# Will this change to a Trainium2 kernel pass its check?

The kernel runs 3 model parts in a row (pe, gru, lumina) on the 8 cores of one Trainium2 chip. It is written with Tile and Bass and kept as a source tree under src/, which a build step joins into one file. The check builds it, runs it in the instruction-level simulator with the race detector on, and compares the outputs with a reference. The source before the change passes.

## The change

~~~diff
--- a/src/lumina/attention.py
+++ b/src/lumina/attention.py
@@ -1,46 +1,20 @@
 from concourse import mybir
 from src.common import attend
-from src.lumina import config as c
 AF = mybir.ActivationFunctionType
 def heads(t):
     r = t["lrope"]
-    return ((r[0:64, 0, :], r[0:64, 1, :], 0, 0), (r[64:128, 0, :], r[64:128, 1, :], 64, 0), (r[0:64, 2, :], t["lk2"][:, :], 0, 1))
-def score(nc, a, t, s, u, hs):
-    s.ro.wait(nc.tensor, 1 if hs[0] == 0 else 3)
-    s.vs.wait(nc.tensor, 2 if u else 0)
-    for h in hs:
-        q, keys, _, _ = heads(t)[h]
-        last = nc.tensor.matmul(a.bank(3 * u + h, 256), lhsT=q[:, 128 * u : 128 * u + 128], rhs=keys, start=True, stop=True)
-    s.s.up(last)
-def maxima(nc, a, t, s, u, hs, n):
-    s.s.wait(nc.vector, n + 1)
-    for h in hs:
-        with nc.allow_low_precision("a maximum rounded to bfloat16 is subtracted from every key alike"):
-            s.nm.up(nc.vector.tensor_reduce(out=t["lnmx"][:, u, h : h + 1], in_=a.bank(3 * u + h, 256), axis=attend.AX.X, op=attend.ALU.max, negate=True))
-def turn_maxima(nc, a, t, k, s):
-    s.nm.wait(nc.tensor, 6)
-    s.ro.wait(nc.tensor, 3)
+    return (r[0:64, 0, :], r[0:64, 1, :]), (r[64:128, 0, :], r[64:128, 1, :]), (r[0:64, 2, :], t["lk2"][:, :])
+def scores(nc, a, t, s, h):
+    s.ro.wait(nc.tensor, 1 if h < 2 else 3)
+    q, keys = heads(t)[h]
     for u in range(2):
-        for h, (_, _, p, slot) in enumerate(heads(t)):
-            last = nc.tensor.transpose(a.bank_bf(6, 128, rows=slice(p, p + 1), at=256 * slot + 128 * u), t["lnmx"][:, u, h : h + 1], k.ident)
-    s.nt.up(last)
-def store_maxima(nc, a, t, s):
-    s.nt.wait(nc.vector, 1)
-    nc.vector.tensor_copy(t["lnmT"][0:1, :, :].rearrange("p n q -> p (n q)"), a.bank_bf(6, 512, rows=slice(0, 1)))
-    s.mt.up(nc.vector.tensor_copy(t["lnmT"][64:65, 0, :], a.bank_bf(6, 256, rows=slice(64, 65))))
-def scores(nc, a, t, s, h):
-    q, keys, p, slot = heads(t)[h]
-    for u in range(2):
-        nc.tensor.matmul(a.bank(h, 256, at=256 * u), lhsT=keys[:, 128 * u : 128 * u + 128], rhs=q, start=u == 0, stop=False, skip_group_check=True)
-    s.mt.wait(nc.tensor, 1)
-    neg = t["lnmT"][p : p + 1, slot, :].unsqueeze(1).broadcast_to([1, 2, 256])
-    last = nc.tensor.matmul(a.bank(h).rearrange("p (u q) -> p u q", u=2), lhsT=t["ones"][p : p + 1, :], rhs=neg, start=False, stop=True, skip_group_check=True)
+        last = nc.tensor.matmul(a.bank(h, 256, at=256 * u), lhsT=keys[:, 128 * u : 128 * u + 128], rhs=q, start=True, stop=True)
     if h:
         s.st2.up(last)
 def exponentials(nc, a, t, s, i):
     s.st2.wait(nc.scalar, i + 1)
     src, hs = (a.bank(0, 1024), slice(0, 2)) if i == 0 else (a.bank(2), slice(2, 3))
-    s.ex.up(nc.scalar.activation(t["lP"][:, hs, :, :].rearrange("p h u q -> p (h u q)"), src, AF.Exp, scale=c.SCALE))
+    s.ex.up(nc.scalar.activation(t["lP"][:, hs, :, :].rearrange("p h u q -> p (h u q)"), src, AF.Exp, bias=t["lsb"][:, 1:2], scale=t["lsb"][:, 0:1]))
 def weigh(nc, a, t, s, h):
     s.ex.wait(nc.tensor, 1 if h < 2 else 2)
     s.vs.wait(nc.tensor, 2)
--- /dev/null
+++ b/src/lumina/attention_true_max.py
@@ -0,0 +1,34 @@
+from concourse import mybir
+from src.common import attend
+from src.lumina import config as c
+from src.lumina.attention import OUT, heads
+AF = mybir.ActivationFunctionType
+def load_flag(nc, t):
+    return nc.values_load(t["lflag"][0:1, 0:1], min_val=0, max_val=1)
+def again(tc, a, t, k, flag):
+    with tc.If(flag != 0, preferred_fallthrough_block=False):
+        for h in range(3):
+            head(tc.nc, a, t, k, h)
+def head(nc, a, t, k, h):
+    q, keys = heads(t)[h]
+    for u in range(2):
+        ps = a.bank(0, 256)
+        nc.tensor.matmul(ps, lhsT=q[:, 128 * u : 128 * u + 128], rhs=keys, start=True, stop=True)
+        with nc.allow_low_precision("a maximum rounded to bfloat16 is subtracted from every key alike"):
+            nc.vector.tensor_reduce(out=t["lnmx"][:, 0:1], in_=ps, axis=attend.AX.X, op=attend.ALU.max, negate=True)
+        row = a.bank_bf(1, 128, rows=slice(0, 1))
+        nc.tensor.transpose(row, t["lnmx"][:, 0:1], k.ident)
+        nc.vector.tensor_copy(t["lnmT"][0:1, 128 * u : 128 * u + 128], row)
+    for u in range(2):
+        ps = a.bank(2, 256)
+        nc.tensor.matmul(ps, lhsT=keys[:, 128 * u : 128 * u + 128], rhs=q, start=True, stop=False)
+        nc.tensor.matmul(ps, lhsT=t["ones"][0:1, :], rhs=t["lnmT"][0:1, :], start=False, stop=True)
+        nc.scalar.activation(t["lP"][:, h, u, :], ps, AF.Exp, scale=c.SCALE)
+    bank, at, out, sums, slot = OUT[h]
+    for u in range(2):
+        v = (0, 64, 192)[h]
+        nc.tensor.matmul(a.bank(bank, 256, at=at), lhsT=t["lV"][:, u, v : v + 128], rhs=t["lP"][:, h, u, :], start=u == 0, stop=u == 1)
+    rc = t["lrc"][out, slot, :]
+    nc.vector.reciprocal(rc, a.bank(bank, 256, rows=sums, at=at))
+    attend.weigh(nc, t["lsend"][out, slot, :, :].rearrange("p r i -> p (r i)"), a.bank(bank, 256, rows=out, at=at), rc)
+
--- /dev/null
+++ b/src/lumina/bound.py
@@ -0,0 +1,27 @@
+from concourse import mybir
+from src.lumina import config as c
+ALU = mybir.AluOpType
+AX = mybir.AxisListType
+PER_SQUARE = c.SCALE * c.HEAD / 2 * (1 + 1 / 64)
+LIMIT = 21.5 / PER_SQUARE
+def squares(nc, t, s, stream, tk):
+    v = nc.vector
+    for ticket in tk["lg"]:
+        stream.need(v, ticket)
+    g = t["lgp"]
+    s.lq.wait(v, s.lq.up(v.tensor_tensor(out=g[:, :], in0=g[:, :], in1=g[:, :], op=ALU.mult)))
+    with nc.allow_low_precision("a bound, with a margin of 1/64"):
+        s.lq.wait(v, s.lq.up(v.tensor_reduce(out=t["lgs"][:, 0:2], in_=g[:, :].rearrange("p (h d) -> p h d", h=2), axis=AX.X, op=ALU.max)))
+        s.ls.up(v.tensor_tensor(out=t["lgs"][:, 2:3], in0=t["lgs"][:, 0:1], in1=t["lgs"][:, 1:2], op=ALU.add))
+def spread(nc, a, t, s):
+    s.ls.wait(nc.tensor, 1)
+    s.lp.up(nc.tensor.matmul(a.bank(3, 1, at=120), lhsT=t["ones"][0:1, :], rhs=t["lgs"][:, 2:3], start=True, stop=True))
+def store(nc, a, t, s):
+    v, sb = nc.vector, t["lsb"]
+    s.lp.wait(v, 1)
+    s.lb.wait(v, s.lb.up(v.tensor_copy(sb[:, 2:3], a.bank(3, 1, at=120))))
+    s.lb.wait(v, s.lb.up(v.tensor_scalar(sb[:, 3:4], sb[:, 2:3], LIMIT, None, ALU.is_le)))
+    s.lb.up(v.tensor_scalar(sb[:, 0:1], sb[:, 3:4], c.SCALE, None, ALU.mult))
+    s.lb.up(v.scalar_tensor_tensor(sb[:, 1:2], sb[:, 2:3], -PER_SQUARE, sb[:, 3:4], ALU.mult, ALU.mult))
+    s.lf2.up(v.tensor_scalar(t["lflag"][:, :], sb[0:1, 2:3], LIMIT, None, ALU.is_gt))
+
--- a/src/lumina/load.py
+++ b/src/lumina/load.py
@@ -14,6 +14,7 @@
         k["lqkv"].append(stream.load(sp, t["lwraw"][:, :, 192 * m : 192 * m + 192], ins[name].rearrange("(c p) n -> p c n", p=128)))
     k["lg"] = [stream.load(sp, t["lgrow"][row : row + 1, 64 * j : 64 * j + 64], ins[f"lumina_g_{x}n"][:].partition_broadcast(1))
                for row, halves in enumerate(("qq", "kk", "qk")) for j, x in enumerate(halves)]
+    k["lg"] += [stream.load(sp, t["lgp"][:, 64 * j : 64 * j + 64], ins[f"lumina_g_{x}n"][:].partition_broadcast(1)) for j, x in enumerate("qk")]
     k["lcs"] = [x for j, name in enumerate(("lumina_cos", "lumina_sin")) for x in rope.load(stream, sp, ins[name], t["lcs"], j, ((0, 2),))]
     return k
 def mlp_down(nc, t, ins, stream):
--- a/src/lumina/plan.py
+++ b/src/lumina/plan.py
@@ -1,4 +1,4 @@
-from src.common.arena import BF, F32
+from src.common.arena import BF, F32, I32
 EARLY = {
     "w_mod": ("A", 0, (128, 12, 1152), BF),
     "modv": ("D", 14336, (65, 384), F32),
@@ -20,6 +20,10 @@
     "lraw": ("D", 4000, (128, 12), F32),
     "lmv": ("D", 4064, (128, 4), F32),
     "lbv": ("D", 64512, (1, 192), BF),
+    "lgp": ("D", 64896, (1, 128), BF),
+    "lgs": ("D", 65152, (1, 4), BF),
+    "lsb": ("D", 2944, (128, 4), F32),
+    "lflag": ("D", 2976, (1, 1), I32),
     "lwqkv": ("D", 31744, (128, 6, 576), BF),
 }
 PLAN = {
@@ -48,8 +52,8 @@
     "lV": ("B", 16256, (128, 2, 320), BF),
     "lP": ("B", 17536, (128, 3, 2, 256), BF),
     "lln": ("B", 59392, (128, 768), F32),
-    "lnmx": ("B", 20640, (128, 2, 4), BF),
-    "lnmT": ("B", 20672, (128, 2, 256), BF),
+    "lnmx": ("B", 20640, (128, 4), BF),
+    "lnmT": ("B", 20672, (128, 256), BF),
     "lrc": ("B", 21696, (128, 3, 256), F32),
     "lsend": ("B", 24768, (128, 2, 8, 32), BF),
     "lrecv": ("B", 25792, (128, 2, 8, 32), BF),
--- a/src/lumina/sections.py
+++ b/src/lumina/sections.py
@@ -3,7 +3,7 @@
 from src.lumina import attention, ln, mlp, proj, qkv
 def attend(tc, a, t, k, stream, tk):
     nc = tc.nc
-    s = Sems(tc, "la", own="sd fin", pe="pj pv ms s nt st2 po", act="q0 lr rs ex ln rc", dve="h2 on vs sq qg tt ro nm mt")
+    s = Sems(tc, "la", own="sd fin", pe="pj pv ms st2 po", act="q0 lr rs ex ln rc", dve="h2 on vs sq qg tt ro")
     done = {}
     a.used.clear()
     with tc.tile_critical(name="lumina_attention", done=done):
@@ -13,9 +13,6 @@
             qkv.values(nc, a, t, s, u)
         qkv.means_and_turns(nc, a, t, k, s, (0, 1))
         qkv.means_and_turns(nc, a, t, k, s, (2,))
-        for u, hs in ((0, (0, 1)), (1, (0, 1)), (0, (2,)), (1, (2,))):
-            attention.score(nc, a, t, s, u, hs)
-        attention.turn_maxima(nc, a, t, k, s)
         for h in range(3):
             attention.scores(nc, a, t, s, h)
         for h in range(3):
@@ -39,9 +36,6 @@
             qkv.store_values(nc, a, t, s, u)
         qkv.turn(nc, a, t, s, (0, 1))
         qkv.turn(nc, a, t, s, (2,))
-        for n, (u, hs) in enumerate(((0, (0, 1)), (1, (0, 1)), (0, (2,)), (1, (2,)))):
-            attention.maxima(nc, a, t, s, u, hs, n)
-        attention.store_maxima(nc, a, t, s)
         attention.divide(nc, a, t, s)
         close(nc, a, s, done, "dve act pe", [(s.sd, ["lsend"])])
 def project(tc, a, t, k, stream, tk):
--- a/src/pe/mlp_section.py
+++ b/src/pe/mlp_section.py
@@ -1,12 +1,12 @@
 from src.common.sems import Sems, close
 from src.gru import drive
 from src.gru import load as gru_load
-from src.lumina import fold, mod, tables
+from src.lumina import bound, fold, mod, tables
 from src.lumina import load as l_load
 from src.pe import mlp
 def section(tc, a, t, k, ins, stream, tk, every):
     nc = tc.nc
-    s = Sems(tc, "pm", own="ge y fin", pe="mt gt bt lt up dn", act="ld", dve="mc bs lf lw lc fy se")
+    s = Sems(tc, "pm", own="ge y fin", pe="mt gt bt lt lp up dn", act="ld", dve="mc bs lf lw lc fy se lq ls lb lf2")
     done = {}
     a.used.clear()
     with tc.tile_critical(name="pe_mlp", done=done):
@@ -24,10 +24,11 @@
             if m == 20:
                 tables.transpose(nc, a, t, k, s)
                 fold.head_vectors(nc, a, t, k, s, stream, tk)
+                bound.spread(nc, a, t, s)
                 mod.columns(nc, a, t, k, s, stream, row)
             if m == 24:
                 fold.biases(nc, a, t, s, stream, tk)
-        for sem in (s.lc, s.mc, s.bs):
+        for sem in (s.lc, s.mc, s.bs, s.lf2):
             sem.wait(nc.tensor, 1)
         for n in range(2):
             mlp.down_g(nc, a, t, s, stream, tk, n)
@@ -35,9 +36,11 @@
             mlp.gelu(nc, a, t, s, m)
             if m == 14:
                 tables.duplicate(nc, t, s, stream, tk)
+        bound.squares(nc, t, s, stream, tk)
         tables.store(nc, a, t, s)
         mod.store_columns(nc, a, t, s)
         fold.store(nc, a, t, s)
+        bound.store(nc, a, t, s)
         fold.projections(nc, t, s, stream, tk)
         drive.selectors(nc, t, k, s)
         for n in range(2):
--- a/src/schedule.py
+++ b/src/schedule.py
@@ -6,6 +6,7 @@
 from src.gru import out as gru_out
 from src.gru import section as gru_section
 from src.gru.plan import PLAN as GRU_PLAN
+from src.lumina import attention_true_max as l_true_max
 from src.lumina import mod, sections
 from src.lumina import out as l_out
 from src.lumina.plan import EARLY as LUMINA_EARLY
@@ -42,8 +43,11 @@
                     body=lambda: gru_section.section(tc, a, t, k, ins, stream, tk, every))
     tc.no_sync_barrier()
     to_first(tc, pe_out.sends_e(t, y0[1]) + gru_out.sends(t, y1), [y0[1][:, :], y1[:, :]], "y1")
-    sections.attend(tc, a, t, k, stream, tk)
-    exchange.scatter(tc, [(t["lrecv"][:, :, :, :], t["lsend"][:, :, :, :])], "R p n S i -> S p n R i")
+    flag = l_true_max.load_flag(nc, t)
+    def before_heads():
+        sections.attend(tc, a, t, k, stream, tk)
+        l_true_max.again(tc, a, t, k, flag)
+    exchange.scatter(tc, [(t["lrecv"][:, :, :, :], t["lsend"][:, :, :, :])], "R p n S i -> S p n R i", before_heads)
     sections.project(tc, a, t, k, stream, tk)
     arrived = exchange.gather(tc, t["lh2_all"][:, :, :, :], t["lh2_own"][:, :, :], "R p q i -> S p R q i")
     for store in (*pe_out.store(nc, y0, outs[0], pid == 0), nc.sync.dma_start(out=outs[1][:, :], in_=y1[:, :], cond=pid == 0)):
~~~

## Review

Nothing has been printed yet besides the change itself, which removes the row maxima from the attention section and adds a bound with a conditional second pass. In src/lumina/plan.py, which region, offset and size does each Lumina tile take, and which lie beside the new lgp, lgs, lsb and lflag?

~~~text
$ cat -n src/lumina/plan.py | sed -n '1,68p'
1	from src.common.arena import BF, F32
2	EARLY = {
3	    "w_mod": ("A", 0, (128, 12, 1152), BF),
4	    "modv": ("D", 14336, (65, 384), F32),
5	    "bmod": ("D", 64512, (65, 384), BF),
6	    "lvrow": ("D", 18688, (12, 128), BF),
7	    "condb": ("D", 18944, (128, 12), BF),
8	    "lwraw": ("C", 0, (128, 12, 576), BF),
9	    "lgrow": ("C", 13824, (3, 128), BF),
10	    "lcs": ("C", 14080, (128, 2, 2, 32), BF),
11	    "lcsdup": ("C", 14336, (128, 2, 2, 128), BF),
12	    "modrow": ("C", 15360, (72, 128), F32),
13	    "cosL": ("C", 15872, (128, 256), BF),
14	    "sinL": ("D", 18944, (128, 256), BF),
15	    "modT": ("D", 15104, (128, 72), F32),
16	    "scaleT": ("D", 15392, (128, 72), F32),
17	    "modb": ("D", 15680, (128, 72), BF),
18	    "lbias": ("D", 3904, (128, 16), F32),
19	    "lgv": ("D", 3968, (128, 4), F32),
20	    "lraw": ("D", 4000, (128, 12), F32),
21	    "lmv": ("D", 4064, (128, 4), F32),
22	    "lbv": ("D", 64512, (1, 192), BF),
23	    "lwqkv": ("D", 31744, (128, 6, 576), BF),
24	}
25	PLAN = {
26	    "lw_oa": ("A", 0, (128, 8, 1536), BF),
27	    "lw_ob": ("A", 24576, (128, 4, 1536), BF),
28	    "lw_gate": ("A", 36864, (128, 12, 512), BF),
29	    "lw_up": ("A", 49152, (128, 12, 512), BF),
30	    "lw_down": ("C", 0, (128, 4, 1536), BF),
31	    "mod2": ("D", 4096, (128, 384), F32),
32	    "mod3": ("D", 5632, (128, 384), F32),
33	    "mod4": ("D", 7168, (128, 384), F32),
34	    "mod5": ("D", 8704, (128, 384), F32),
35	    "lt32": ("D", 10240, (128, 384), F32),
36	    "lxm": ("D", 11776, (128, 384), F32),
37	    "lh1": ("D", 13312, (128, 384), BF),
38	    "hn_own": ("B", 0, (128, 6, 32), BF),
39	    "hn_all": ("C", 12288, (128, 8, 6, 32), BF),
40	    "hn2": ("B", 3456, (128, 6, 256), BF),
41	    "lqg": ("B", 6528, (128, 3, 256), BF),
42	    "lsq": ("B", 8064, (128, 3, 256), BF),
43	    "lq0": ("B", 9600, (128, 3, 256), BF),
44	    "lrs": ("B", 11136, (128, 3, 256), BF),
45	    "ltmp": ("B", 12672, (128, 3, 256), BF),
46	    "lrope": ("B", 14208, (128, 3, 256), BF),
47	    "lk2": ("B", 15744, (64, 256), BF),
48	    "lV": ("B", 16256, (128, 2, 320), BF),
49	    "lP": ("B", 17536, (128, 3, 2, 256), BF),
50	    "lln": ("B", 59392, (128, 768), F32),
51	    "lnmx": ("B", 20640, (128, 2, 4), BF),
52	    "lnmT": ("B", 20672, (128, 2, 256), BF),
53	    "lrc": ("B", 21696, (128, 3, 256), F32),
54	    "lsend": ("B", 24768, (128, 2, 8, 32), BF),
55	    "lrecv": ("B", 25792, (128, 2, 8, 32), BF),
56	    "lrb": ("B", 26816, (128, 4, 32), BF),
57	    "lmodh": ("B", 27648, (128, 384), F32),
58	    "lh2": ("B", 29184, (128, 384), BF),
59	    "lh2_own": ("B", 29952, (128, 12, 32), BF),
60	    "lh2_all": ("B", 30720, (128, 8, 12, 32), BF),
61	    "lsg": ("B", 36864, (128, 4, 256), F32),
62	    "lhid": ("B", 40960, (128, 4, 256), BF),
63	    "lps0": ("B", 43008, (128, 1536), BF),
64	    "lps1": ("B", 46080, (128, 1536), BF),
65	    "lpr": ("B", 49152, (128, 2, 1536), BF),
66	    "lout": ("B", 55296, (128, 2, 1536), BF),
67	    "ly": ("B", 64512, (128, 384), BF),
68	}
~~~

The plan read puts lgv, lraw and lmv between 3968 and 4064 in D and bmod at 64512. How does the arena turn these offsets into addresses, and does it check overlap?

~~~text
$ cat -n src/common/arena.py | sed -n '1,50p'
1	from concourse import mybir
2	BF = mybir.dt.bfloat16
3	F32 = mybir.dt.float32
4	I32 = mybir.dt.int32
5	SIZE = {BF: 2, F32: 4, I32: 4}
6	REGIONS = {"A": (0, 65536), "B": (65536, 65536), "C": (131072, 16384), "D": (147456, 65344)}
7	TOTAL = 212800
8	BANK = 512
9	class Tensors(dict):
10	    def __init__(self, used):
11	        super().__init__()
12	        self.used = used
13	    def __getitem__(self, name):
14	        self.used.add(name)
15	        return super().__getitem__(name)
16	class Arena:
17	    def __init__(self, nc):
18	        self.nc = nc
19	        base = -(-nc.sbuf_base // 32) * 32
20	        self.slab = nc.alloc_sbuf_tensor("arena_slab", [128, TOTAL], mybir.dt.uint8)
21	        self.base = base
22	        self.pairs = [nc.alloc_psum_tensor(f"banks{2 * i}{2 * i + 1}", [128, 2 * BANK], F32) for i in range(4)]
23	        self.used = set()
24	        self.t = Tensors(self.used)
25	    def place(self, plan):
26	        for name, (region, offset, shape, dtype) in plan.items():
27	            start, room = REGIONS[region]
28	            size = SIZE[dtype]
29	            for n in shape[1:]:
30	                size *= n
31	            assert offset % 32 == 0 and offset + size <= room, (name, offset, size, room)
32	            assert name not in self.t, name
33	            self.t[name] = self.nc.alloc_sbuf_tensor_at(name, list(shape), dtype, offset=self.base + start + offset)
34	        return self.t
35	    def bank(self, i, cols=BANK, rows=slice(0, 128), at=0):
36	        start = BANK * (i % 2) + at
37	        assert start + cols <= 2 * BANK
38	        self.used.add(i // 2)
39	        return self.pairs[i // 2][rows, start : start + cols]
40	    def bank_bf(self, i, cols=2 * BANK, rows=slice(0, 128), at=0):
41	        return self.bank(i, cols // 2, rows, at // 2).bitcast(BF)
42	    def whole(self, *names):
43	        out = []
44	        for n in names:
45	            x = self.pairs[n] if isinstance(n, int) else dict.__getitem__(self.t, n)
46	            out.append(x[tuple(slice(None) for _ in x.shape)])
47	        return out
48	    def touched(self, *but):
49	        names = [n for n in self.used if n not in but]
50	        return self.whole(*sorted(names, key=str))
~~~

Offsets are bytes: bmod spans 64512 to 65280 (384 columns of 2 bytes), so lgp at 64896 and lgs at 65152 lie inside it on partition 0. lgp is filled by two loads added beside the lg loads. In which function of src/lumina/load.py do they stand, on which queue, and where is bmod loaded?

~~~text
$ cat -n src/lumina/load.py | sed -n '1,40p'
1	from src.common import rope
2	from src.lumina import config as c
3	def modulation(nc, t, ins, stream):
4	    sp = nc.sync
5	    k = {"cond": stream.load(sp, t["lvrow"][:, :], ins["lumina_cond"][0, :].rearrange("(c p) -> c p", p=128))}
6	    k["b_mod"] = [stream.load(sp, t["bmod"][32 * n : 32 * n + 1, :], ins["lumina_b_mod"][c.W * n : c.W * n + c.W].partition_broadcast(1)) for n in range(3)]
7	    w = ins["lumina_w_mod"].rearrange("(c p) n -> p c n", p=128)
8	    k["w_mod"] = [stream.load(sp, t["w_mod"][:, 4 * m : 4 * m + 4, :], w[:, 4 * m : 4 * m + 4, :]) for m in range(3)]
9	    return k
10	def projections(nc, t, ins, stream):
11	    sp = nc.sync
12	    k = {"lqkv": []}
13	    for m, name in enumerate(("lumina_w_q", "lumina_w_k", "lumina_w_v")):
14	        k["lqkv"].append(stream.load(sp, t["lwraw"][:, :, 192 * m : 192 * m + 192], ins[name].rearrange("(c p) n -> p c n", p=128)))
15	    k["lg"] = [stream.load(sp, t["lgrow"][row : row + 1, 64 * j : 64 * j + 64], ins[f"lumina_g_{x}n"][:].partition_broadcast(1))
16	               for row, halves in enumerate(("qq", "kk", "qk")) for j, x in enumerate(halves)]
17	    k["lcs"] = [x for j, name in enumerate(("lumina_cos", "lumina_sin")) for x in rope.load(stream, sp, ins[name], t["lcs"], j, ((0, 2),))]
18	    return k
19	def mlp_down(nc, t, ins, stream):
20	    return {"lw_down": [stream.load(nc.sync, t["lw_down"][:, :, :], ins["lumina_w_down"].rearrange("(c p) n -> p c n", p=128))]}
21	def gate_up(nc, t, ins, stream):
22	    k = {"lw_gu": []}
23	    for m in range(2):
24	        for name, src in (("lw_gate", "lumina_w_gate"), ("lw_up", "lumina_w_up")):
25	            w = ins[src].rearrange("(c p) n -> p c n", p=128)
26	            k["lw_gu"].append(stream.load(nc.sync, t[name][:, 6 * m : 6 * m + 6, :], w[:, 6 * m : 6 * m + 6, :]))
27	    return k
28	def w_o(nc, t, ins, stream):
29	    w = ins["lumina_w_o"].rearrange("(s d) n -> d s n", d=192)
30	    k = {"lw_o": [stream.load(nc.sync, t["lw_oa"][:, 4 * m : 4 * m + 4, :], w[0:128, 4 * m : 4 * m + 4, :]) for m in range(2)]}
31	    for odd in range(2):
32	        k["lw_o"].append(stream.load(nc.sync, t["lw_ob"][64 * odd : 64 * odd + 64, :, :], w[128:192, odd::2, :]))
33	    return k
34	def rows(nc, t, every, stream):
35	    k, flat = [], every.rearrange("r o f -> (r o f)")
36	    for j in range(2, 6):
37	        for g in range(4):
38	            at = c.D * j + c.W * g
39	            k.append(stream.load(nc.sync, t[f"mod{j}"][32 * g : 32 * g + 32, :], flat[at : at + c.W].partition_broadcast(32)))
40	    return {"mod_rows": k}
~~~

bmod shares bytes with lgp and lgs, so its last reader matters. Where does src/lumina/mod.py read bmod, and how does it use the banks and semaphores around mod.columns and store_columns?

~~~text
$ cat -n src/lumina/mod.py | sed -n '1,44p'
1	from concourse import mybir
2	from src.common import exchange
3	from src.common.arena import F32
4	from src.lumina import config as c
5	AF = mybir.ActivationFunctionType
6	ALU = mybir.AluOpType
7	def turn_cond(nc, a, t, k, s, stream, tk):
8	    stream.need(nc.tensor, tk["cond"])
9	    s.ct.up(nc.tensor.transpose(a.bank_bf(6, 12), t["lvrow"][:, :], k.ident[0:12, 0:12]))
10	def product(nc, a, t, s, stream, tk, chunks):
11	    s.cs.wait(nc.tensor, 1)
12	    for ch in chunks:
13	        stream.need(nc.tensor, tk["w_mod"][ch // 4])
14	        for n in range(3):
15	            last = nc.tensor.matmul(a.bank(7, c.W, rows=slice(32 * n, 32 * n + 1)), lhsT=t["condb"][:, ch : ch + 1], rhs=t["w_mod"][:, ch, c.W * n : c.W * n + c.W], start=ch == 0, stop=False)
16	    if ch == c.K - 1:
17	        s.md.up(last)
18	def silu(nc, a, t, s):
19	    s.ct.wait(nc.scalar, 1)
20	    s.cs.up(nc.scalar.activation(t["condb"][:, :], a.bank_bf(6, 12), AF.Silu))
21	def bias(nc, a, t, s, stream, tk):
22	    for n in range(3):
23	        row = slice(32 * n, 32 * n + 1)
24	        stream.need(nc.tensor, tk["b_mod"][n])
25	        last = nc.tensor.matmul(a.bank(7, c.W, rows=row), lhsT=t["ones"][row, 0:1], rhs=t["bmod"][row, :], start=False, stop=True)
26	    s.mb.up(last)
27	def store(nc, a, t, s):
28	    s.mb.wait(nc.scalar, 1)
29	    for n in range(3):
30	        row = slice(32 * n, 32 * n + 1)
31	        s.mv.up(nc.scalar.copy(t["modv"][row, :], a.bank(7, c.W, rows=row)))
32	def gather(tc, t):
33	    every = tc.nc.dram_tensor("mod_all", [8, 3, c.W], F32)
34	    exchange.gather(tc, every[:, :, :], t["modv"][0:65:32, :], "R p f -> S R p f")
35	    return every[:, :, :]
36	def columns(nc, a, t, k, s, stream, ticket):
37	    stream.need(nc.tensor, ticket)
38	    s.mt.up(nc.tensor.transpose(a.bank(3, 72), t["modrow"][:, :], k.ident32[0:72, 0:72]))
39	def store_columns(nc, a, t, s):
40	    s.mt.wait(nc.vector, 1)
41	    ps = a.bank(3, 72)
42	    nc.vector.tensor_copy(t["modT"][:, :], ps)
43	    nc.vector.tensor_copy(t["modb"][:, :], ps)
44	    s.mc.up(nc.vector.tensor_scalar(t["scaleT"][:, :], ps, 1.0, None, ALU.add))
~~~

The section that gains the bound is src/pe/mlp_section.py. In which order do the tensor, scalar and vector streams stand there, and which semaphores guard their transfers?

~~~text
$ cat -n src/pe/mlp_section.py | sed -n '1,45p'
1	from src.common.sems import Sems, close
2	from src.gru import drive
3	from src.gru import load as gru_load
4	from src.lumina import fold, mod, tables
5	from src.lumina import load as l_load
6	from src.pe import mlp
7	def section(tc, a, t, k, ins, stream, tk, every):
8	    nc = tc.nc
9	    s = Sems(tc, "pm", own="ge y fin", pe="mt gt bt lt up dn", act="ld", dve="mc bs lf lw lc fy se")
10	    done = {}
11	    a.used.clear()
12	    with tc.tile_critical(name="pe_mlp", done=done):
13	        tk |= gru_load.small(nc, t, ins, stream)
14	        row = stream.load(nc.sync, t["modrow"][:, :], every.rearrange("r o (c p) -> (r o c) p", p=128))
15	        s.up.wait(nc.sync, mlp.M // 2)
16	        tk |= gru_load.w_in(nc, t, ins, stream)
17	        s.up.wait(nc.sync, mlp.M)
18	        tk |= gru_load.weights(nc, t, ins, stream)
19	        s.lw.wait(nc.sync, 1)
20	        s.bt.wait(nc.sync, 1)
21	        tk |= l_load.mlp_down(nc, t, ins, stream)
22	        for m in range(mlp.M):
23	            mlp.up(nc, a, t, s, stream, tk, m)
24	            if m == 20:
25	                tables.transpose(nc, a, t, k, s)
26	                fold.head_vectors(nc, a, t, k, s, stream, tk)
27	                mod.columns(nc, a, t, k, s, stream, row)
28	            if m == 24:
29	                fold.biases(nc, a, t, s, stream, tk)
30	        for sem in (s.lc, s.mc, s.bs):
31	            sem.wait(nc.tensor, 1)
32	        for n in range(2):
33	            mlp.down_g(nc, a, t, s, stream, tk, n)
34	        for m in range(mlp.M):
35	            mlp.gelu(nc, a, t, s, m)
36	            if m == 14:
37	                tables.duplicate(nc, t, s, stream, tk)
38	        tables.store(nc, a, t, s)
39	        mod.store_columns(nc, a, t, s)
40	        fold.store(nc, a, t, s)
41	        fold.projections(nc, t, s, stream, tk)
42	        drive.selectors(nc, t, k, s)
43	        for n in range(2):
44	            mlp.finish(nc, a, t, s, "g", n)
45	        close(nc, a, s, done, "dve act pe", [(s.ge, ["hid", 0, 2]), (s.y, ["y_g"])], [every])
~~~

The loads pass through stream.load and bound.squares calls stream.need on the vector engine. How does src/common/stream.py count and order loads against earlier readers of the same bytes?

~~~text
$ cat -n src/common/stream.py | sed -n '1,23p'
1	DEPTH = 12
2	class Stream:
3	    def __init__(self, tc):
4	        self.tc = tc
5	        self.rings = {}
6	        self.seen = {}
7	    def load(self, queue, out, in_):
8	        key = str(queue.engine)
9	        if key not in self.rings:
10	            self.rings[key] = [0, [self.tc.alloc_semaphore(f"load_{key.split('.')[-1]}_{i}") for i in range(DEPTH)]]
11	        ring = self.rings[key]
12	        turn, sem = ring[0] // DEPTH, ring[1][ring[0] % DEPTH]
13	        if turn:
14	            queue.wait_ge(sem, 16 * turn)
15	        queue.dma_start(out=out, in_=in_).then_inc(sem, 16)
16	        ring[0] += 1
17	        return sem, 16 * (turn + 1)
18	    def need(self, engine, ticket):
19	        sem, value = ticket
20	        key = (str(engine.engine), sem.num)
21	        if value > self.seen.get(key, 0):
22	            engine.wait_ge(sem, value)
23	            self.seen[key] = value
~~~

The section's order shows bound.spread at m == 20 of the tensor loop waiting for ls, whose raise on vector is written after the loop of mlp.gelu calls. Does mlp.gelu in src/pe/mlp.py run on vector, and which bank order ties it to mlp.up?

~~~text
$ cat -n src/pe/mlp.py | sed -n '1,42p'
1	from concourse import mybir
2	from src.pe import config as c
3	from src.pe.proj import OWN, bc
4	AF = mybir.ActivationFunctionType
5	ALU = mybir.AluOpType
6	M = c.HIDDEN // 128
7	UP_BANKS = (0, 1, 4, 5)
8	LATE = 16
9	ORDER = tuple(range(LATE, M)) + tuple(range(LATE))
10	def up(nc, a, t, s, stream, tk, m):
11	    pe = nc.tensor
12	    half, at = m // 16, 128 * (m % 16)
13	    if m % 16 == 0:
14	        for ticket in tk["w_up", half]:
15	            stream.need(pe, ticket)
16	    s.ge.wait(pe, m - 3)
17	    ps = a.bank(UP_BANKS[m % 4], 160)
18	    for ch in range(c.K):
19	        last = pe.matmul(ps, lhsT=t[f"w_up{half}"][:, ch, at : at + 128], rhs=t["h2T"][:, ch, :], start=ch == 0, stop=ch == c.K - 1)
20	    s.up.up(last)
21	def gelu(nc, a, t, s, m):
22	    s.up.wait(nc.scalar, m + 1)
23	    s.ge.up(nc.scalar.activation(t["hid"][:, m, :], a.bank(UP_BANKS[m % 4], 160), AF.Gelu_apprx_tanh, bias=t["vec"][:, 16 + m : 17 + m]))
24	def down_g(nc, a, t, s, stream, tk, n):
25	    for i, m in enumerate(ORDER):
26	        s.ge.wait(nc.tensor, m + 1)
27	        stream.need(nc.tensor, tk["w_down"][m // 4])
28	        last = nc.tensor.matmul(a.bank(2 + n, rows=slice(0, 96)), lhsT=t["hid"][:, m, 0:96], rhs=t["w_down"][:, m, 512 * n : 512 * n + 512], start=i == 0, stop=i == M - 1)
29	    s.dn.up(last)
30	def down_e(nc, a, t, i):
31	    m = ORDER[i]
32	    for n in range(2):
33	        last = nc.tensor.matmul(a.bank(6, rows=slice(64 * n, 64 * n + 64)), lhsT=t["hid"][:, m, 96:160], rhs=t["w_down"][:, m, 512 * n : 512 * n + 512], start=i == 0, stop=i == M - 1)
34	    return last
35	def finish(nc, a, t, s, own, n=0):
36	    rows, cols = slice(0, OWN[own]), slice(512 * n, 512 * n + 512)
37	    if own == "g":
38	        s.dn.wait(nc.vector, n + 1)
39	    tmp = t["bb_" + own][:, cols]
40	    s.fy.up(nc.vector.tensor_tensor(out=tmp, in0=a.bank(2 + n if own == "g" else 6, rows=rows), in1=bc(t, own, 2)[:, cols], op=ALU.mult))
41	    s.fy.wait(nc.vector, s.fy.count())
42	    s.y.up(nc.vector.tensor_tensor(out=t["y_" + own][:, cols], in0=t["xb_" + own][:, cols], in1=tmp, op=ALU.add))
~~~

mlp.gelu runs on scalar, so vector does not wait there; down_g writes bank 3 for n = 1 behind the lf2 wait. In src/lumina/tables.py, on which engine do duplicate, transpose and store run, and what do they await ahead of bound.squares?

~~~text
$ cat -n src/lumina/tables.py | sed -n '1,20p'
1	from src.common import rope
2	def duplicate(nc, t, s, stream, tk):
3	    for ticket in tk["lcs"]:
4	        stream.need(nc.scalar, ticket)
5	    for j in range(2):
6	        for h in range(2):
7	            last = rope.duplicate(nc, t["lcs"], t["lcsdup"], 2, j, h)
8	    s.ld.up(last)
9	def transpose(nc, a, t, k, s):
10	    s.ld.wait(nc.tensor, 1)
11	    for j in range(2):
12	        for n in range(2):
13	            last = rope.transpose(nc, t["lcsdup"], j, n, 2, n, k.ident, a.bank(2, 256, at=256 * j))
14	    s.lt.up(last)
15	def store(nc, a, t, s):
16	    s.lt.wait(nc.vector, 1)
17	    for j, out in enumerate(("cosL", "sinL")):
18	        dst = t[out][:, :].rearrange("p (s m i) -> p s m i", s=8, m=2)
19	        last = nc.vector.tensor_copy(dst, a.bank(2, 256, at=256 * j).rearrange("p (m s i) -> p s m i", m=2, s=8))
20	    s.lc.up(last)
~~~

tables.duplicate waits on scalar and tables.store on vector for lt alone, so bound.squares has none of tables ahead of it. Where are l_load.projections, l_load.modulation, mod.bias and stream.load's bmod users called?

~~~text
$ grep -rnE 'l_load\.|lumina_load|load\.projections|mod\.(bias|store|product|gather)|\bmod\.[a-z_]+\(|bmod|b_mod' src
src/main.py:5:    vecs = {n: (MESH,) for n in ("pe_b_q", "pe_b_k", "pe_b_v", "lumina_b_mod")}
src/pe/front.py:97:        tk.update(l_load.modulation(nc, t, ins, stream))
src/pe/mlp_section.py:21:        tk |= l_load.mlp_down(nc, t, ins, stream)
src/pe/mlp_section.py:27:                mod.columns(nc, a, t, k, s, stream, row)
src/pe/mlp_section.py:39:        mod.store_columns(nc, a, t, s)
src/pe/back.py:14:        mod.turn_cond(nc, a, t, k, s, stream, tk)
src/pe/back.py:15:        mod.product(nc, a, t, s, stream, tk, range(6))
src/pe/back.py:18:        mod.product(nc, a, t, s, stream, tk, range(6, 12))
src/pe/back.py:19:        mod.bias(nc, a, t, s, stream, tk)
src/pe/back.py:22:        mod.silu(nc, a, t, s)
src/pe/back.py:25:        mod.store(nc, a, t, s)
src/pe/back.py:46:        tk |= l_load.projections(nc, t, ins, stream)
src/gru/section.py:43:        tk |= l_load.gate_up(nc, t, ins, stream)
src/gru/section.py:45:        tk |= l_load.w_o(nc, t, ins, stream)
src/gru/section.py:46:        tk |= l_load.rows(nc, t, every, stream)
src/schedule.py:37:    every = mod.gather(tc, t)
src/lumina/plan.py:5:    "bmod": ("D", 64512, (65, 384), BF),
src/lumina/mod.py:24:        stream.need(nc.tensor, tk["b_mod"][n])
src/lumina/mod.py:25:        last = nc.tensor.matmul(a.bank(7, c.W, rows=row), lhsT=t["ones"][row, 0:1], rhs=t["bmod"][row, :], start=False, stop=True)
src/lumina/load.py:6:    k["b_mod"] = [stream.load(sp, t["bmod"][32 * n : 32 * n + 1, :], ins["lumina_b_mod"][c.W * n : c.W * n + c.W].partition_broadcast(1)) for n in range(3)]
~~~

The grep puts l_load.projections at src/pe/back.py line 46 and mod.bias, the reader of bmod, at line 19 of that file. Which waits stand on the queue between them, so that lgp's load at D 64896 follows the read of bmod?

~~~text
$ cat -n src/pe/back.py | sed -n '1,51p'
1	from src.common.sems import Sems, close
2	from src.lumina import load as l_load
3	from src.lumina import mod
4	from src.pe import ln_m, load, proj
5	def section(tc, a, t, k, ins, stream, tk):
6	    nc = tc.nc
7	    s = Sems(tc, "pb", own="h2 mv fin", pe="vt ct md mb pj fm tr", act="vec cs", dve="pp px bb xa st ag fi fo hr", pool="gm ve rs xm")
8	    done = {}
9	    a.used.clear()
10	    with tc.tile_critical(name="pe_back", done=done):
11	        ln_m.vectors(nc, a, t, k, s, stream, tk)
12	        proj.project(nc, a, t, s, "g")
13	        proj.project(nc, a, t, s, "e")
14	        mod.turn_cond(nc, a, t, k, s, stream, tk)
15	        mod.product(nc, a, t, s, stream, tk, range(6))
16	        ln_m.transpose(nc, a, t, k, s, "g")
17	        ln_m.fold_mix(nc, a, t, k, s)
18	        mod.product(nc, a, t, s, stream, tk, range(6, 12))
19	        mod.bias(nc, a, t, s, stream, tk)
20	        ln_m.transpose(nc, a, t, k, s, "e")
21	        ln_m.store_vectors(nc, a, t, s)
22	        mod.silu(nc, a, t, s)
23	        for own in "ge":
24	            ln_m.store(nc, a, t, s, nc.scalar, own)
25	        mod.store(nc, a, t, s)
26	        proj.prepare(nc, t, s, stream, tk)
27	        for n in range(2):
28	            proj.add(nc, a, t, s, "g", n)
29	            ln_m.stats(nc, t, s, "g", n)
30	        ln_m.aggregate(nc, t, s, "g")
31	        proj.add(nc, a, t, s, "e")
32	        ln_m.stats(nc, t, s, "e")
33	        ln_m.aggregate(nc, t, s, "e")
34	        ln_m.normalize(nc, t, s, "g")
35	        ln_m.fold_out(nc, a, t, s)
36	        ln_m.store(nc, a, t, s, nc.vector, "g")
37	        ln_m.normalize(nc, t, s, "e")
38	        ln_m.store(nc, a, t, s, nc.vector, "e")
39	        ln_m.prepare(nc, t, s)
40	        for own in "ge":
41	            ln_m.rstd(nc, t, k, s, own)
42	        s.pj.wait(nc.gpsimd, 3)
43	        s.gm.up(nc.gpsimd.memset(t["gh0"][:, :], 0.0))
44	        ln_m.residual(nc, t, s)
45	        s.pj.wait(nc.sync, 3)
46	        tk |= l_load.projections(nc, t, ins, stream)
47	        s.md.wait(nc.sync, 1)
48	        tk["w_down"] = load.down(nc, t, ins, stream, 0) + tk["w_down"]
49	        s.gm.wait(nc.sync, 1)
50	        s.bb.wait(nc.sync, 2)
51	        close(nc, a, s, done, "dve act pe pool", [(s.mv, ["modv", 3]), (s.h2, ["h2T", 0, 2])])
~~~

Only a wait for pj at 3 stands directly ahead of l_load.projections on nc.sync at lines 45 and 46, while mod.bias at line 19 follows the two proj.project calls on tensor. Where does src/pe/proj.py raise pj, and is any raise later than mod.bias?

~~~text
$ cat -n src/pe/proj.py | sed -n '1,38p'
1	from concourse import mybir
2	from src.pe import config as c
3	ALU = mybir.AluOpType
4	OWN = {"g": 96, "e": 128}
5	def bc(t, own, j):
6	    return t["bc_" + own][0 : OWN[own], j, :]
7	def fold_scale(nc, t, s, stream, tk):
8	    s.ro.wait(nc.gpsimd, 12)
9	    stream.need(nc.gpsimd, tk["bc"][0])
10	    for ch in range(c.K):
11	        stream.need(nc.gpsimd, tk["w_o"][ch // 4])
12	        s.wo.up(nc.gpsimd.tensor_tensor(out=t["w_o"][:, ch, :], in0=t["w_o"][:, ch, :], in1=t["bc_g"][:, 0, :], op=ALU.mult))
13	def prepare(nc, t, s, stream, tk):
14	    v = nc.vector
15	    for ticket in tk["bc"] + tk["bc_e"]:
16	        stream.need(v, ticket)
17	    for i, own in enumerate("ge"):
18	        tmp, xb = t["bb_" + own][:, :], t["xb_" + own][:, :]
19	        s.pp.up(v.tensor_tensor(out=tmp, in0=bc(t, own, 0), in1=bc(t, own, 1), op=ALU.mult))
20	        s.pp.wait(v, i + 1)
21	        s.px.up(v.tensor_tensor(out=xb, in0=t["xo_" + own][:, :], in1=tmp, op=ALU.add))
22	def project(nc, a, t, s, own):
23	    if own == "g":
24	        for n in range(2):
25	            for ch in range(8):
26	                last = nc.tensor.matmul(a.bank(n, rows=slice(0, 96)), lhsT=t["recv_g"][:, ch, :], rhs=t["w_o"][:, ch, 512 * n : 512 * n + 512], start=ch == 0, stop=ch == 7)
27	            s.pj.up(last)
28	    else:
29	        for ch in range(8):
30	            for n in range(2):
31	                last = nc.tensor.matmul(a.bank(2, rows=slice(64 * n, 64 * n + 64)), lhsT=t["recv_e"][:, ch, :], rhs=t["w_o"][:, ch, 512 * n : 512 * n + 512], start=ch == 0, stop=ch == 7)
32	        s.pj.up(last)
33	def add(nc, a, t, s, own, n=0):
34	    s.pj.wait(nc.vector, n + 1 if own == "g" else 3)
35	    s.px.wait(nc.vector, 1 if own == "g" else 2)
36	    rows, cols = slice(0, OWN[own]), slice(512 * n, 512 * n + 512)
37	    xb = t["xb_" + own][:, cols]
38	    s.xa.up(nc.vector.tensor_tensor(out=xb, in0=a.bank(n if own == "g" else 2, rows=rows), in1=xb, op=ALU.add))
~~~

proj.project raises pj three times before mod.bias on tensor, with no raise after it, so the queue may load lgp over bmod row 0 before line 25 of mod.py reads it. The race on bmod needs the loads ahead of projections on nc.sync, since a ring wait could order lgp. What do the queue lines around 97 in src/pe/front.py issue and wait for before the back section starts?

~~~text
$ cat -n src/pe/front.py | sed -n '60,100p'
60	                ln_a.stats(nc, t, s, stream, tk, i)
61	            elif op == "G":
62	                ln_a.aggregate(nc, t, s, i)
63	            elif op == "N":
64	                ln_a.normalize(nc, t, s, i)
65	            elif op in "xy":
66	                qkv.square(nc, t, s, UNIT[NORM[op]](i))
67	            elif op == "X":
68	                qkv.store_norms(nc, a, t, s, 2 * i)
69	            elif op == "F":
70	                qkv.frame(nc, t, s, i)
71	            elif op == "Z":
72	                qkv.key_bound(nc, t, s)
73	            elif op == "A":
74	                ln_a.gain(nc, t, s, stream, tk)
75	            elif op == "W":
76	                ln_a.scale_weights(nc, t, s, stream, tk, nc.vector, range(3, 8))
77	            else:
78	                qkv.combine(nc, a, t, s, UNIT[op.upper()](i))
79	    def late(n):
80	        for engine, order in zip((pe, act, dve), LATE[n] if n < len(LATE) else ()):
81	            engine(order)
82	    done = {}
83	    a.used.clear()
84	    with tc.tile_critical(name="pe_front", done=done):
85	        tk.update(load.first(nc, t, ins, stream))
86	        nc.scalar.preload_act_table_set("natural_log_exp_and_others")
87	        tk.update(load.second(nc, t, ins, stream, tk))
88	        for i in range(c.TILES):
89	            ln_a.rstd(nc, t, k, s, i)
90	        pe(PE)
91	        act(ACT)
92	        dve(DVE)
93	        attention.programs(nc, a, t, k, s, late)
94	        s.vv.wait(nc.sync, 5)
95	        s.ro.wait(nc.sync, 12)
96	        tk["w_down"] = load.down(nc, t, ins, stream, 1)
97	        tk.update(l_load.modulation(nc, t, ins, stream))
98	        proj.fold_scale(nc, t, s, stream, tk)
99	        close(nc, a, s, done, "dve act pe pool")
100	    return tk
~~~

The front section issues modulation on nc.sync at line 97 as its last load and back.py puts only the pj wait on that queue ahead of projections, so lgp's ring turns lead to loads of front, not to mod.bias. Does the check report the unordered pair of mod.bias reading bmod and the load of lgp?

## Verdict

1. The change replaces row maxima with a bound, adds lgp, lgs, lsb and lflag, and passes attention to the scatter as before_heads.
2. Offsets are bytes (arena.py 25-33). bmod covers D 64512 to 65280 (384 x 2), partition 0 included. lgp covers 64896 to 65152, so both share these 256 bytes. lbv ends at 64896.
3. Reader: mod.bias (mod.py 25) takes all of bmod's row 0 on tensor, at back.py 19. Writer: projections on nc.sync, back.py 46, behind pj at 3. proj.py 27 and 32 raise pj three times, before mod.bias; the queue's wait for md (back.py 47) comes after projections.
4. A ring wait (stream.py 13-14) is for the load twelve earlier: modulation makes 7, projections 9 before lgp, so the ring waits of lgp are for w_mod loads, not for mod.bias. Nothing orders read and overwrite. Before, no load there touched bmod.
5. lgs is written in the later section.
6. Tensor waits for ls at m == 20; before raising it, vector waits in this section for the lg loads and for lq, which vector itself raises, and gelu is on scalar: no cycle. Bank 3 is guarded by lp and lf2.
7. Open: the scheduler's acceptance of before_heads in the scatter. The race in step 4 weighs most.

Forecast: data race.

## The check

~~~text
tile_stack_pe_gru_lumina.py: 49 modules, 2144 lines
E   concourse.bass_interp.WorkerRaceCondition: Worker process crashed during simulation: 1 (exit code 1), 2 (exit code 1), 3 (exit code 1), 4 (exit code 1), 5 (exit code 1), 6 (exit code 1), 7 (exit code 1), 8 (exit code 1)
E   Worker 1 raised bass_rust.RaceCondition: Single-core race (core 0)
E   WRITE(timed_kernel/lgp_190) without proper synchronization with prior op READ(timed_kernel/bmod_172) which is PE instruction #576, but this WRITE is only synchronized with PE instructions through #529. The current op is SDMA packets on HWDGE queue of SP (qSPDynamicHW) engines 0 (#58 on engine 0).
E   Prior Instruction I-1956 :  PE Matmult wait:S[load_SP_7]>=64 out=[dt.float32@banks67_set+512:[[1024, 1], [1, 384]]] in=[dt.bfloat16@timed_kernel/bmod_172_set:[[384, 1], [1, 384]], dt.bfloat16@timed_kernel/ones_161_set:[[128, 1], [1, 1]]] start_tensor_calc=False stop_tensor_calc=True tile_size=(32, 32) tile_position=(0, 0)  layer=timed_kernel
E   Current Instruction I-2073 :  SP DMACopy wait:S[load_SP_10]>=64 out=[dt.bfloat16@timed_kernel/lgp_190_set:[[128, 1], [1, 64]]] in=[dt.bfloat16@lumina_g_qn_set:[[64, 1], [1, 64]]] queue=qSPDynamicHW mode=Copy oob_is_err=True cce_op=AluOpType.bypass single_packet=False ant_dge_precooked=True  update:S[load_SP_10]+=16 layer=timed_kernel
E   Prior READ AP: PhysicalAccessPattern(ap=[[384, 1], [1, 384]], offset=0, dtype=dt.bfloat16, dynamic_ap_info=None, memref='timed_kernel/bmod_172', memsetref='timed_kernel/bmod_172_set', shape_register=None, bass_ap=None)
E   Current WRITE AP: PhysicalAccessPattern(ap=[[128, 1], [1, 64]], offset=0, dtype=dt.bfloat16, dynamic_ap_info=None, memref='timed_kernel/lgp_190', memsetref='timed_kernel/lgp_190_set', shape_register=None, bass_ap=None)
E   Shadow view of prior READ:664
E   Shadow view of current WRITE:994
E   Prior Instruction Traceback:
E     File "test_sim_stack_pe_gru_lumina.py", line 1161, in test_tile_stack_pe_gru_lumina
E       _rtest()
E     File "test_sim_stack_pe_gru_lumina.py", line 867, in test_tile_stack_pe_gru_lumina
E       _ret = tile_stack_pe_gru_lumina_kernel(tc, ins, outs)
E     File "src/main.py:8, in tile_stack_pe_gru_lumina_kernel
E       schedule__run(tc, ins, outs)
E     File "src/schedule.py:37, in schedule__run
E       pe_back__section(tc, a, t, k, ins, stream, tk)
E     File "src/pe/back.py:19, in pe_back__section
E       lumina_mod__bias(nc, a, t, s, stream, tk)
E     File "src/lumina/mod.py:25, in lumina_mod__bias
E       last = nc.tensor.matmul(a.bank(7, lumina_config__W, rows=row), lhsT=t["ones"][row, 0:1], rhs=t["bmod"][row, :], start=False, stop=True)
E   Current Instruction Traceback:
E     File "test_sim_stack_pe_gru_lumina.py", line 1161, in test_tile_stack_pe_gru_lumina
E       _rtest()
E     File "test_sim_stack_pe_gru_lumina.py", line 867, in test_tile_stack_pe_gru_lumina
E       _ret = tile_stack_pe_gru_lumina_kernel(tc, ins, outs)
E     File "src/main.py:8, in tile_stack_pe_gru_lumina_kernel
E       schedule__run(tc, ins, outs)
E     File "src/schedule.py:37, in schedule__run
E       pe_back__section(tc, a, t, k, ins, stream, tk)
E     File "src/pe/back.py:46, in pe_back__section
E       tk |= lumina_load__projections(nc, t, ins, stream)
E     File "src/lumina/load.py:17, in lumina_load__projections
E       k["lg"] += [stream.load(sp, t["lgp"][:, 64 * j : 64 * j + 64], ins[f"lumina_g_{x}n"][:].partition_broadcast(1)) for j, x in enumerate("qk")]
E     File "src/common/stream.py:15, in load
E       queue.dma_start(out=out, in_=in_).then_inc(sem, 16)
E   caused by RuntimeError: in instruction I-2073: OpDebugInfo(OpDebugInfoData { op_name: None, tensorizer_id: None, filename: Some("tile_stack_pe_gru_lumina.py"), lineno: Some(163), bass_funcname: Some("common_stream__Stream.load"), kernel_name: Some("test_tile_stack_pe_gru_lumina:timed_kernel"), 
E   (The other workers' errors are in this exception's `raised`, and on stderr.)
1 failed
~~~

## Finding the cause

The check reports the write of lgp racing the matmul on bmod in mod.bias, as the lines showed. src/pe/plan.py places vrow at D 64256 with 256 bytes, the size of lgp. Who loads and reads vrow, and does every use precede pj?

~~~text
$ grep -rnE 'vrow|"recv_g"|6(3[0-9]|4[0-9]|5[0-9])[0-9][0-9],' src
src/pe/proj.py:26:                last = nc.tensor.matmul(a.bank(n, rows=slice(0, 96)), lhsT=t["recv_g"][:, ch, :], rhs=t["w_o"][:, ch, 512 * n : 512 * n + 512], start=ch == 0, stop=ch == 7)
src/pe/plan.py:36:    "bvrow": ("D", 18176, (1, 128), BF),
src/pe/plan.py:47:    "recv_g": ("D", 37376, (128, 8, 96), BF),
src/pe/plan.py:56:    "ones": ("D", 64000, (128, 128), BF),
src/pe/plan.py:57:    "vrow": ("D", 64256, (48, 128), BF),
src/pe/ln_m.py:11:    s.vt.up(nc.tensor.transpose(a.bank_bf(3, 48, at=64), t["vrow"][:, :], k.ident[0:48, 0:48]))
src/pe/ln_a.py:28:    s.be.up(nc.scalar.copy(t["bvrow"][:, :], a.bank(1, 128, rows=slice(0, 1), at=64)))
src/pe/load.py:32:    k["vec"] = [stream.load(nc.sync, t["vrow"][row : row + n, :], ins[name].rearrange("(c p) -> c p", p=128)) for name, row, n in VECS]
src/pe/qkv.py:121:        last = nc.tensor.matmul(ps, lhsT=t["ones"][0:1, :], rhs=t["bvrow"][:, :], start=False, stop=True)
src/schedule.py:36:    tk = exchange.scatter(tc, [(t["recv_g"][:, :, :], t["send_g"][:, :, :]), (t["recv_e"][:, :, :], t["send_e"][:, :, :])], body=before_mix)
src/common/arena.py:6:REGIONS = {"A": (0, 65536), "B": (65536, 65536), "C": (131072, 16384), "D": (147456, 65344)}
src/lumina/plan.py:5:    "bmod": ("D", 64512, (65, 384), BF),
src/lumina/plan.py:6:    "lvrow": ("D", 18688, (12, 128), BF),
src/lumina/plan.py:22:    "lbv": ("D", 64512, (1, 192), BF),
src/lumina/plan.py:23:    "lgp": ("D", 64896, (1, 128), BF),
src/lumina/plan.py:24:    "lgs": ("D", 65152, (1, 4), BF),
src/lumina/plan.py:71:    "ly": ("B", 64512, (128, 384), BF),
src/lumina/mod.py:9:    s.ct.up(nc.tensor.transpose(a.bank_bf(6, 12), t["lvrow"][:, :], k.ident[0:12, 0:12]))
src/lumina/load.py:5:    k = {"cond": stream.load(sp, t["lvrow"][:, :], ins["lumina_cond"][0, :].rearrange("(c p) -> c p", p=128))}
~~~

The grep shows load.py line 32 as the writer of vrow and ln_m.py line 11 as its reader; lgp would fit 64256 to 64512. Is line 11 in ln_m.vectors, which back.py runs on tensor ahead of both proj.project calls that raise pj?

~~~text
$ cat -n src/pe/ln_m.py | sed -n '1,30p'
1	from concourse import mybir
2	from src.common import norm
3	from src.pe import config as c
4	from src.pe.proj import OWN, bc
5	AF = mybir.ActivationFunctionType
6	ALU = mybir.AluOpType
7	SLOT = {"g": 10, "e": 11}
8	def vectors(nc, a, t, k, s, stream, tk):
9	    for ticket in tk["vec"]:
10	        stream.need(nc.tensor, ticket)
11	    s.vt.up(nc.tensor.transpose(a.bank_bf(3, 48, at=64), t["vrow"][:, :], k.ident[0:48, 0:48]))
12	def store_vectors(nc, a, t, s):
13	    s.vt.wait(nc.scalar, 1)
14	    s.vec.up(nc.scalar.copy(t["vec"][:, :], a.bank_bf(3, 48, at=64)))
15	def mv(t, own):
16	    return t["mv"][0 : OWN[own], SLOT[own], :]
17	def rs(t, own):
18	    return t["rs"][0 : OWN[own], SLOT[own] : SLOT[own] + 1]
19	def stats(nc, t, s, own, n=0):
20	    s.xa.wait(nc.vector, n + 1 if own == "g" else 3)
21	    raw = t["raw"][0 : OWN[own], SLOT[own] - 10, 6 * n : 6 * n + 6]
22	    s.st.up(nc.vector.bn_stats(out=raw, in_=t["xb_" + own][:, 512 * n : 512 * n + 512]))
23	def aggregate(nc, t, s, own):
24	    parts = 2 if own == "g" else 1
25	    s.st.wait(nc.vector, 2 if own == "g" else 3)
26	    s.ag.up(nc.vector.bn_aggr(out=mv(t, own), in_=t["raw"][0 : OWN[own], SLOT[own] - 10, 0 : 6 * parts]))
27	    if own == "e":
28	        s.ag.wait(nc.vector, 2)
29	        s.fi.up(norm.fold_in(nc, mv(t, "e")))
30	def fold_mix(nc, a, t, k, s):
~~~

Line 11 stands in ln_m.vectors, at back.py line 11 before proj.project, so the pj wait covers vrow's reader. lgs at 65152 still lies in bmod. Does vector's ln_m.store in the back section await a tensor raise that comes after mod.bias?

~~~text
$ cat -n src/pe/ln_m.py | sed -n '30,89p'
30	def fold_mix(nc, a, t, k, s):
31	    s.fi.wait(nc.tensor, 1)
32	    s.fm.up(norm.fold_mix(nc, a.bank(3, 2), k.mix2, mv(t, "e")))
33	def fold_out(nc, a, t, s):
34	    s.fm.wait(nc.vector, 1)
35	    s.fo.up(nc.vector.tensor_copy(mv(t, "e"), a.bank(3, 2)))
36	    s.fo.wait(nc.vector, 1)
37	    s.fo.up(norm.fold_out(nc, mv(t, "e")))
38	def rstd(nc, t, k, s, own):
39	    if own == "g":
40	        s.ag.wait(nc.gpsimd, 1)
41	    else:
42	        s.fo.wait(nc.gpsimd, 2)
43	    s.rs.up(norm.rstd(nc, mv(t, own)[:, 1:2], rs(t, own), k.mhalf[0 : OWN[own], 0:1], c.EPS, s.ve, 1.0 if own == "g" else -1.0))
44	def normalize(nc, t, s, own):
45	    s.rs.wait(nc.vector, 1 if own == "g" else 2)
46	    s.hr.up(norm.normalize(nc, t["h2_" + own][:, :], t["xb_" + own][:, :], mv(t, own)[:, 0:1], rs(t, own)))
47	def transpose(nc, a, t, k, s, own):
48	    h = t["h2_" + own]
49	    if own == "g":
50	        s.hr.wait(nc.tensor, 1)
51	        for ch in range(c.K):
52	            ps = a.bank_bf(4 + ch // 5, 96, at=128 * (ch % 5))
53	            last = nc.tensor.transpose(ps, h[:, 128 * ch : 128 * ch + 128], k.ident[0:96, 0:96])
54	            if ch in (4, 7):
55	                s.tr.up(last)
56	    else:
57	        s.hr.wait(nc.tensor, 2)
58	        s.fo.wait(nc.tensor, 1)
59	        for j in range(4):
60	            last = nc.tensor.transpose(a.bank_bf(3 - j // 2, 128, at=128 * (j % 2)), h[:, 128 * j : 128 * j + 128], k.ident)
61	            if j % 2:
62	                s.tr.up(last)
63	def scale(nc, t, s, eng, ch, out, ps):
64	    g, b = t["vec"][:, ch : ch + 1], t["vec"][:, 8 + ch : 9 + ch]
65	    if eng is nc.scalar:
66	        s.h2.up(eng.activation(out, ps, AF.Identity, bias=b, scale=g))
67	    else:
68	        s.h2.up(eng.tensor_scalar(out, ps, g, b, ALU.mult, ALU.add))
69	def store(nc, a, t, s, eng, own):
70	    on_act = eng is nc.scalar
71	    s.vec.wait(eng, 1)
72	    if own == "g":
73	        s.tr.wait(eng, 2 if on_act else 1)
74	        for ch in range(5, 8) if on_act else range(5):
75	            scale(nc, t, s, eng, ch, t["h2T"][:, ch, 0:96], a.bank_bf(4 + ch // 5, 96, at=128 * (ch % 5)))
76	    else:
77	        s.tr.wait(eng, 4 if on_act else 3)
78	        for j in range(2, 4) if on_act else range(2):
79	            for f in range(2):
80	                scale(nc, t, s, eng, 4 * f + j, t["h2T"][:, 4 * f + j, 96:160], a.bank_bf(3 - j // 2, 64, at=128 * (j % 2) + 64 * f))
81	def prepare(nc, t, s):
82	    s.px.wait(nc.vector, 2)
83	    for own in "ge":
84	        s.bb.up(nc.vector.tensor_tensor(out=t["bb_" + own][:, :], in0=bc(t, own, 2), in1=bc(t, own, 3), op=ALU.mult))
85	def residual(nc, t, s):
86	    s.h2.wait(nc.gpsimd, 16)
87	    s.bb.wait(nc.gpsimd, 2)
88	    for own in "ge":
89	        s.xm.up(nc.gpsimd.tensor_tensor(out=t["xb_" + own][:, :], in0=t["xb_" + own][:, :], in1=t["bb_" + own][:, :], op=ALU.add))
~~~

The previous lines are to decide lgs; the loader of vrow also matters for the overwrite by lgp. Does src/pe/load.py load vrow ahead of the front section's other loads, so that its arrival is known before lgp's load starts?

~~~text
$ cat -n src/pe/load.py | sed -n '1,46p'
1	from concourse import bass
2	from src.common import rope
3	from src.pe import config as c
4	VECS = (("pe_g_m", 0, 8), ("pe_b_m", 8, 8), ("pe_b_up", 16, 32))
5	BC = ("pe_ls_a", "pe_b_o", "pe_ls_m", "pe_b_down")
6	def first(nc, t, ins, stream):
7	    k = {"w": [], "cs": []}
8	    sp, pool = nc.sync, nc.gpsimd
9	    x = ins["pe_x"].rearrange("(n p) d -> p n d", p=128)
10	    weights = {0: (1, "pe_w_k"), 1: (0, "pe_w_q"), 2: (2, "pe_w_v")}
11	    for i in range(c.TILES):
12	        k["x", i] = stream.load(sp, t["x"][:, i, :], x[:, i, :])
13	        if i in weights:
14	            m, name = weights[i]
15	            k["w"].append(stream.load(sp, t["wraw"][:, m, :, :], ins[name].rearrange("(p j) n -> p j n", j=8)))
16	        if i in (3, 4):
17	            k["cs"] += rope.load(stream, sp, ins[("pe_cos", "pe_sin")[i - 3]], t["csrow"], i - 3, ((0, 4), (512, 4), (1024, 2)))
18	    k["gb"] = [stream.load(pool, t["gb_a"][:, j, :], ins[name].rearrange("(p j) -> p j", j=8)) for j, name in enumerate(("pe_g_a", "pe_b_a"))]
19	    k["bqk"] = [stream.load(pool, t["bqk"][:, j : j + 1], ins[name].rearrange("(p o) -> p o", o=1)) for j, name in enumerate(("pe_b_q", "pe_b_k"))]
20	    k["bv"] = stream.load(pool, t["bvraw"][:, :], ins["pe_b_v"][:].partition_broadcast(1))
21	    return k
22	def own_rows(nc, t, ins, pid):
23	    g = ins["pe_x"][c.FIRST :, :].rearrange("(t s) d -> t s d", t=c.STEPS)
24	    for s in range(c.STEPS):
25	        nc.gpsimd.dma_start(out=t["xo_g"][16 * s : 16 * s + 16, :], in_=g[s, bass.ds(pid * 16, 16), :])
26	    for n in range(2):
27	        nc.gpsimd.dma_start(out=t["xo_e"][64 * n : 64 * n + 64, :], in_=ins["pe_x"][bass.ds(pid * 64, 64), 512 * n : 512 * n + 512])
28	def second(nc, t, ins, stream, tk):
29	    k = {}
30	    for ticket in tk["w"] + tk["cs"] + tk["gb"] + tk["bqk"] + [tk["bv"]]:
31	        stream.need(nc.sync, ticket)
32	    k["vec"] = [stream.load(nc.sync, t["vrow"][row : row + n, :], ins[name].rearrange("(c p) -> c p", p=128)) for name, row, n in VECS]
33	    k["bc"] = [stream.load(nc.sync, t["bc_g"][:, j, :], ins[name][:].partition_broadcast(128)) for j, name in enumerate(BC)]
34	    k["bc_e"] = []
35	    for n in range(2):
36	        for ticket in k["bc"]:
37	            stream.need(nc.sync, ticket)
38	        k["bc_e"].append(stream.load(nc.sync, t["bc_e"][64 * n : 64 * n + 64, :, :], t["bc_g"][64 * n : 64 * n + 64, :, 512 * n : 512 * n + 512]))
39	    w_o, w_up = (ins[n].rearrange("(c p) n -> p c n", p=128) for n in ("pe_w_o", "pe_w_up"))
40	    k["w_o"] = [stream.load(nc.sync, t["w_o"][:, 4 * m : 4 * m + 4, :], w_o[:, 4 * m : 4 * m + 4, :]) for m in range(2)]
41	    for half in range(2):
42	        k["w_up", half] = [stream.load(nc.sync, t[f"w_up{half}"][:, 2 * m : 2 * m + 2, :], w_up[:, 2 * m : 2 * m + 2, 2048 * half : 2048 * half + 2048]) for m in range(4)]
43	    return k
44	def down(nc, t, ins, stream, part):
45	    w = ins["pe_w_down"].rearrange("(c p) n -> p c n", p=128)
46	    return [stream.load(nc.sync, t["w_down"][:, 4 * m : 4 * m + 4, :], w[:, 4 * m : 4 * m + 4, :]) for m in range(4 * part, 4 * part + 4)]
~~~

load.py line 32 loads vrow in front and ln_m.py lines 9 and 10 wait for it ahead of the read in line 11, and vector's wait for tr at 3 follows mod.bias, so lgs stays ordered with bmod. Does the check pass once lgp lies on vrow's bytes instead of bmod's?

The message names the load of lgp, issued from projections at load.py line 17 on the SP queue, racing the matmul of mod.py line 25 that reads bmod, PE instruction 576; the load is synchronized only through PE instruction 529. The change placed lgp at D 64896 in plan.py line 23, inside bmod, which spans 64512 to 65280. back.py line 45 waits for pj at 3, raised by proj.project before mod.bias, so the load may overwrite row 0 of bmod before its read. The bytes of vrow, 64256 to 64512, suit lgp: its reader in ln_m.py line 11 runs on tensor at back.py line 11, before the raises of pj, and that reader waits for vrow's own loads.

~~~diff
--- a/src/lumina/plan.py
+++ b/src/lumina/plan.py
@@ -20,7 +20,7 @@
     "lraw": ("D", 4000, (128, 12), F32),
     "lmv": ("D", 4064, (128, 4), F32),
     "lbv": ("D", 64512, (1, 192), BF),
-    "lgp": ("D", 64896, (1, 128), BF),
+    "lgp": ("D", 64256, (1, 128), BF),
     "lgs": ("D", 65152, (1, 4), BF),
     "lsb": ("D", 2944, (128, 4), F32),
     "lflag": ("D", 2976, (1, 1), I32),
~~~

The race between lgp and bmod disappears, since the pj wait now covers the last reader of the shared bytes. The check likely passes; the second pass inside the scatter's body, which the reported run did not reach, remains the open risk.

~~~text
tile_stack_pe_gru_lumina.py: 49 modules, 2144 lines
Relative error of output 0 in the simulator: 3.132e-03
Relative error of output 1 in the simulator: 4.552e-03
Relative error of output 2 in the simulator: 4.999e-03
1 passed
~~~

## Why

In src/lumina/plan.py the change placed lgp at D 64896, inside bmod, which spans 64512 to 65280. projections issues the load of lgp on nc.sync behind a wait for pj at 3 (src/pe/back.py, line 45). proj.project makes its three raises of pj on tensor before mod.bias reads row 0 of bmod, so that wait did not cover the read. Worker 1's RaceCondition names this pair: the write was synchronized with PE instructions only through 529, the read was 576. Moving lgp alone to 64256, over vrow, whose reader in ln_m.vectors precedes the raises of pj, made the check pass.

In these runs, a load in projections behind the pj wait held over bytes whose earlier contents tensor last read by pj's third raise, and failed over bytes whose earlier contents tensor read after it.

Read before the verdict: src/lumina/plan.py:1-68, src/common/arena.py:1-50, src/lumina/load.py:1-40, src/lumina/mod.py:1-44, src/pe/mlp_section.py:1-45, src/common/stream.py:1-23, src/pe/mlp.py:1-42, src/lumina/tables.py:1-20, src/pe/back.py:1-51, src/pe/proj.py:1-38, src/pe/front.py:60-100.
